# Will this change to a Trainium2 kernel pass its check?

The kernel runs 3 model parts in a row (whispe, codegen350, persimmon) on the 8 cores of one Trainium2 chip. It is written with Tile and Bass and kept as a source tree under src/, which a build step joins into one file. The check builds it, runs it in the instruction-level simulator with the race detector on, and compares the outputs with a reference. The source before the change passes.

## The change

~~~diff
--- a/src/codegen350/order.py
+++ b/src/codegen350/order.py
@@ -15,7 +15,8 @@
     heads(K, 0)
     K.pool.wait_ge(*quadnorm.arrived(K, 4))
     before.deal(K, 2)
-    fuse.chunk(K, 2)
+    for k in (2, 3, 4):
+        fuse.chunk(K, k)
     heads(K, 1)
     before_out.send(K, 0)
     before_out.send(K, 1)
@@ -30,7 +31,7 @@
     ffn.gelu(K, 1, 1)
     K.act.preload_act_table_set("exp_and_others")
     K.pe.wait_ge(S.ve, 2)
-    scores.maxima_row(K, HEADS, 3, 1)
+    scores.maxima_row(K, HEADS, 3, 1, on_dve=True)
     ffn.hidden(K, 1, 0, 0)
     qkv.wait_heads(K)
     softmax.piece(K, HEADS, 3, 1, 0)
@@ -56,13 +57,12 @@
     softmax.piece(K, HEADS, 4, 0, 0)
     softmax.piece(K, HEADS, 4, 0, 1)
     before_out.add(K, 2)
-    for k in (3, 4):
-        fuse.chunk(K, k)
     K.pool.wait_ge(S.r_p[3][1], exchange.HERE)
     before_out.send(K, 2)
     softmax.values(K, HEADS, 4, 0, 0)
     softmax.values(K, HEADS, 4, 0, 1)
     ffn.mixed(K, 0)
+    fuse.chunk(K, 5)
     ffn.hidden(K, 0, 0, 0)
     ffn.hidden(K, 0, 0, 1)
     out.add(K, 1)
@@ -77,7 +77,7 @@
     quadnorm.turn(K, 5, 2)
     for T in range(2):
         ffn.down(K, 0, 1, T)
-    for k in (5, 6, 7):
+    for k in (6, 7):
         fuse.chunk(K, k)
     K.pool.wait_ge(*quadnorm.arrived(K, 5))
     for n in range(2):
--- a/src/common/scores.py
+++ b/src/common/scores.py
@@ -31,7 +31,7 @@
     K.dve.wait_ge(S.sc, u - 3)
     i = 2 * h + T
     K.dve.tensor_reduce(out=m.mcol[:, r % 2, i : i + 1], in_=out[:, 0 : A.keys], axis=AX.X, op=ALU.max, negate=True).then_inc(S.mx, 1)
-def maxima_row(K, A, r, b, bank=None):
+def maxima_row(K, A, r, b, bank=None, on_dve=False):
     S, m, n = K.sem, K.mem, A.piece0[r]
     out = m.bank(4 + n % 2 if bank is None else bank).bitcast(BF)[64:65, 0:512]
     K.pe.wait_ge(S.mx, 4 * r + 4)
@@ -40,6 +40,7 @@
     for i in range(4):
         ins = K.pe.transpose(out[:, 128 * i : 128 * i + 128], m.mcol[:, r % 2, i : i + 1], m.ident[:])
     ins.then_inc(S.mr, 1)
-    K.act.wait_ge(S.mr, r + 1)
-    K.act.copy(out=m.qa[64:65, :, block(b)], in_=out.rearrange("o (h q) -> o h q", h=2)).then_inc(S.mq, 1)
+    eng = K.dve if on_dve else K.act
+    eng.wait_ge(S.mr, r + 1)
+    (K.dve.tensor_copy if on_dve else K.act.copy)(out=m.qa[64:65, :, block(b)], in_=out.rearrange("o (h q) -> o h q", h=2)).then_inc(S.mq, 1)
 
--- a/src/persimmon/loads.py
+++ b/src/persimmon/loads.py
@@ -1,7 +1,8 @@
 from src.common.kit import row
 from src.common.stream import gated
 from src.persimmon.config import DOWN
-BEHIND = {4: "r_p11", 8: "r_h3", 11: "r_h4", 25: "r_p31", 28: "r_h5"}
+BACKGROUND = 13
+BEHIND = {13: "r_h4", 28: "r_h5"}
 def loads(K):
     S, m, w = K.sem, K.mem, lambda n: K.ins["persimmon_" + n]
     wu = w("w_up").rearrange("(f j p u) n -> p (f j) u n", f=2, j=4, u=2)
--- a/src/persimmon/order.py
+++ b/src/persimmon/order.py
@@ -4,8 +4,10 @@
 from src.persimmon import ffn, fuse, out
 def layer(K):
     fuse.bias_rows(K)
+    K.pe.wait_ge(K.sem.hs, 6)
+    consts.warm(K, 20, 6)
     fuse.bias_sum(K)
-    consts.warm(K, 24, 0)
+    consts.warm(K, 8, 6)
     for m in range(8):
         ffn.up(K, m)
         if m % 2:
--- a/src/schedule.py
+++ b/src/schedule.py
@@ -23,7 +23,9 @@
     stream.stream(K, first.load("wo2"), whispe_weights[2:])
     stream.stream(K, first.load("xq0"), first_loads.own_tokens(K))
     stream.stream(K, second.load("wq"), second_loads.loads(K))
-    stream.stream(K, third.load("wu0"), third_loads.loads(K))
+    last_weights, at = third_loads.loads(K), third_loads.BACKGROUND
+    stream.stream(K, third.load("wu0"), last_weights[:at], depth=2)
+    stream.stream(K, third.load("wu0") + at, last_weights[at:])
     K.sp.wait_ge(*quadnorm.arrived(K, 5))
     landed_rows(K, K.sp, (0, 1), K.sem.got0)
 def finish(K):
--- a/src/whispe/order.py
+++ b/src/whispe/order.py
@@ -91,9 +91,12 @@
     for step, *what in steps:
         step(*what)
 def blocks(K):
+    K.pe.wait_ge(K.sem.tq4, 2)
+    consts.warm(K, 10, 0)
     oproj.turn(K, 1)
+    consts.warm(K, 5, 0)
     oproj.project(K, 1)
-    K.pe.wait_ge(K.sem.tq4, 2)
+    consts.warm(K, 14, 0)
     for m in range(4):
         ffn.up(K, 0, m)
         if m == 0:
@@ -117,10 +120,10 @@
             fuse.chunk(K, m // 2)
     tables.widen(K)
     ffn.down_first(K, 1)
+    pieces(K, 1)
+    deal(K, 1)
     out.add(K, 0)
     next_norm.read(K, 0)
-    pieces(K, 1)
-    deal(K, 1)
     quadnorm.combine(K, 3)
     next_norm.finish(K, 0)
     fuse.columns(K)
~~~

## Review

The diff moves fuse.chunk in src/codegen350/order.py: chunks 3 and 4 join chunk 2 ahead of heads(K, 1), and chunk 5 goes ahead of ffn.hidden(K, 0, 0, 0). It also moves one maxima_row copy to K.dve. Which calls stand around those points in the whole order, and what does the file import as fuse, scores and ffn?

~~~text
$ cat -n src/codegen350/order.py | sed -n '1,80p'
1	from src.codegen350 import ffn, out, qkv
2	from src.codegen350.config import HEADS
3	from src.common import exchange, quadnorm, scores, softmax
4	from src.persimmon import fuse
5	from src.persimmon import norm as next_norm
6	from src.whispe import order as before
7	from src.whispe import out as before_out
8	def layer(K):
9	    S = K.sem
10	    ffn.up(K, 0, 0)
11	    ffn.gelu(K, 0, 0)
12	    quadnorm.turn(K, 4, 1)
13	    ffn.up(K, 0, 1)
14	    ffn.gelu(K, 0, 1)
15	    heads(K, 0)
16	    K.pool.wait_ge(*quadnorm.arrived(K, 4))
17	    before.deal(K, 2)
18	    fuse.chunk(K, 2)
19	    heads(K, 1)
20	    before_out.send(K, 0)
21	    before_out.send(K, 1)
22	    ffn.up(K, 1, 0)
23	    ffn.gelu(K, 1, 0)
24	    K.pe.wait_ge(S.rr, 4)
25	    K.pe.wait_ge(S.ev, 6)
26	    K.pe.wait_ge(S.hs, 5)
27	    scores.score_half(K, HEADS, 3, 1, 0, banks=(5, 6))
28	    scores.score_half(K, HEADS, 3, 1, 1, after=12)
29	    ffn.up(K, 1, 1)
30	    ffn.gelu(K, 1, 1)
31	    K.act.preload_act_table_set("exp_and_others")
32	    K.pe.wait_ge(S.ve, 2)
33	    scores.maxima_row(K, HEADS, 3, 1)
34	    ffn.hidden(K, 1, 0, 0)
35	    qkv.wait_heads(K)
36	    softmax.piece(K, HEADS, 3, 1, 0)
37	    softmax.piece(K, HEADS, 3, 1, 1)
38	    ffn.hidden(K, 1, 1, 0)
39	    softmax.values(K, HEADS, 3, 1, 0)
40	    softmax.piece(K, HEADS, 3, 1, 2)
41	    ffn.hidden(K, 1, 0, 1)
42	    softmax.values(K, HEADS, 3, 1, 1)
43	    softmax.piece(K, HEADS, 3, 1, 3)
44	    ffn.hidden(K, 1, 1, 1)
45	    softmax.values(K, HEADS, 3, 1, 2)
46	    softmax.values(K, HEADS, 3, 1, 3)
47	    ffn.mixed(K, 1)
48	    scores.score_half(K, HEADS, 4, 0, 0, banks=(5, 6))
49	    ffn.turn_mix(K, 1)
50	    scores.score_half(K, HEADS, 4, 0, 1, banks=(5, 6))
51	    for n in range(2):
52	        for T in range(2):
53	            ffn.down(K, 1, n, T)
54	        ffn.deal(K, 1, n)
55	    scores.maxima_row(K, HEADS, 4, 0)
56	    softmax.piece(K, HEADS, 4, 0, 0)
57	    softmax.piece(K, HEADS, 4, 0, 1)
58	    before_out.add(K, 2)
59	    for k in (3, 4):
60	        fuse.chunk(K, k)
61	    K.pool.wait_ge(S.r_p[3][1], exchange.HERE)
62	    before_out.send(K, 2)
63	    softmax.values(K, HEADS, 4, 0, 0)
64	    softmax.values(K, HEADS, 4, 0, 1)
65	    ffn.mixed(K, 0)
66	    ffn.hidden(K, 0, 0, 0)
67	    ffn.hidden(K, 0, 0, 1)
68	    out.add(K, 1)
69	    next_norm.read(K)
70	    ffn.turn_mix(K, 0)
71	    ffn.hidden(K, 0, 1, 0)
72	    quadnorm.combine(K, 5)
73	    next_norm.finish(K)
74	    ffn.hidden(K, 0, 1, 1)
75	    ffn.down(K, 0, 0, 0)
76	    ffn.down(K, 0, 0, 1)
77	    quadnorm.turn(K, 5, 2)
78	    for T in range(2):
79	        ffn.down(K, 0, 1, T)
80	    for k in (5, 6, 7):
~~~

The order shows fuse from src.persimmon, chunk 2 at line 18, chunks 3 and 4 at lines 59-60, and chunks 5 to 7 from line 80. The hazards opened so far are the banks or tiles a chunk writes, and its waits on weights. In src/persimmon/fuse.py, which memory, engine and semaphores does chunk use, and what do bias_rows and bias_sum (src/persimmon/order.py hunk) wait for?

~~~text
$ cat -n src/persimmon/fuse.py | sed -n '1,60p'
1	from src.common.kit import ACT, ALU
2	from src.common.stream import landed
3	from src.persimmon.config import load
4	GAIN, BIAS, UP = 8, 16, 4
5	def chunk(K, c):
6	    S, m = K.sem, K.mem
7	    j, u = divmod(c, 2)
8	    K.act.wait_ge(*landed(K, load(f"wu{8 + c}")))
9	    if c >= 2:
10	        K.act.wait_ge(S.fu, c - 1)
11	    tmp = m.tmp3[:, c % 2, :]
12	    K.act.activation(out=tmp, in_=m.wu3[:, 8 + c, :], func=ACT.Copy, scale=m.colb[:, u, GAIN + 4 + j : GAIN + 5 + j]).then_inc(S.fa, 1)
13	    K.dve.wait_ge(*landed(K, load(f"wu{c}")))
14	    if c == 0:
15	        K.dve.wait_ge(S.zp, 3)
16	    K.dve.wait_ge(S.fa, c + 1)
17	    g0 = m.colb[:, u, GAIN + j : GAIN + j + 1]
18	    K.dve.scalar_tensor_tensor(out=m.w3[:, c, :], in0=m.wu3[:, c, :], scalar=g0, in1=tmp, op0=ALU.mult, op1=ALU.add).then_inc(S.fu, 1)
19	def columns(K):
20	    m = K.mem
21	    src = m.colb[:, 0:2, BIAS : BIAS + 8].rearrange("p u r -> p r u").unsqueeze(3).broadcast_to([128, 8, 2, 32])
22	    K.dve.tensor_copy(out=m.bcol[:].rearrange("p (r u) x -> p r u x", u=2), in_=src).then_inc(K.sem.bc, 1)
23	def bias_rows(K):
24	    S, m = K.sem, K.mem
25	    K.pe.wait_ge(S.bc, 1)
26	    K.pe.wait_ge(S.mq, 5)
27	    K.pe.wait_ge(S.ge, 20)
28	    for n in range(2):
29	        for s in range(4):
30	            for g in range(4):
31	                c = 4 * s + g
32	                if n == 0:
33	                    K.pe.wait_ge(*landed(K, load(f"wu{c}")))
34	                ins = K.pe.matmul(
35	                    m.bank(n)[32 * g : 32 * g + 32], lhsT=m.bcol[:, c, :], rhs=m.wu3[:, c, 512 * n : 512 * n + 512], start=s == 0, stop=s == 3
36	                )
37	        ins.then_inc(S.br, 1)
38	    for n in range(2):
39	        K.act.wait_ge(S.br, n + 1)
40	        K.act.copy(out=m.brow[:, 512 * n : 512 * n + 512], in_=m.bank(n)).then_inc(S.be, 1)
41	def bias_sum(K):
42	    S, m, out = K.sem, K.mem, K.mem.bank(7)[:, 0:8]
43	    K.pe.wait_ge(S.be, 2)
44	    for t in range(8):
45	        ins = K.pe.matmul(out[:, t : t + 1], lhsT=m.brow[:, 128 * t : 128 * t + 128], rhs=m.ones[:, 0:1], start=True, stop=True)
46	    ins.then_inc(S.bs, 1)
47	    K.dve.wait_ge(S.bs, 1)
48	    up = m.colb[:, 2:4, UP : UP + 4].rearrange("p v r -> p r v")
49	    K.dve.scalar_tensor_tensor(
50	        out=m.bup3[:].rearrange("p (r v) -> p r v", v=2), in0=out.rearrange("p (r v) -> p r v", v=2), scalar=1.0 / 32, in1=up, op0=ALU.mult, op1=ALU.add
51	    ).then_inc(S.bu, 1)
~~~

chunk waits on ACT for wu{8+c} and fu, and on DVE for wu{c} and fa; it writes tmp3 and w3. bias_sum writes bank 7 on PE after be 2, and DVE reads it after bs 1. The diff removes the gates 4, 8, 11 and 25 from BEHIND in src/persimmon/loads.py. What do these loads write, in which order, and how does BEHIND apply to them?

~~~text
$ cat -n src/persimmon/loads.py | sed -n '1,40p'
1	from src.common.kit import row
2	from src.common.stream import gated
3	from src.persimmon.config import DOWN
4	BEHIND = {4: "r_p11", 8: "r_h3", 11: "r_h4", 25: "r_p31", 28: "r_h5"}
5	def loads(K):
6	    S, m, w = K.sem, K.mem, lambda n: K.ins["persimmon_" + n]
7	    wu = w("w_up").rearrange("(f j p u) n -> p (f j) u n", f=2, j=4, u=2)
8	    wd = w("w_down").rearrange("(k p) n -> p k n", p=128)
9	    out = [
10	        *[(m.wu3[:, c], wu[:, c // 2, c % 2]) for low in range(8) for c in (low, low + 8)],
11	        *[
12	            (m.wd3[:, k, cols], wd[:, k, cols], (S.fu, 8) if k < 2 else (S.q, 9) if k < 6 else (S.zp, 3))
13	            for k in DOWN for cols in (slice(0, 1024), slice(1024, 2048))
14	        ],
15	        (m.bd3[:], row(w("b_down")), (S.dn, 12)),
16	    ]
17	    return gated(K, out, BEHIND)
~~~

The chunk hazards lie in w3, wu3 and tmp3, those of the maxima row in qa and its PSUM bank, and those of consts.warm in its bank; the added warm calls pass 6 or 0. Where over src/ are the third layer's tiles placed (w3, wu3, tmp3, brow), where are def warm, def stream, gated and landed, and who touches the semaphores mq, hs and tq4?

~~~text
$ grep -rnE '\b(w3|wu3|tmp3|wd3)\b *=|"(w3|wu3|tmp3|wd3|wup3|qa|brow)"|def (warm|stream|gated|landed|load)\b|S\.mq\b|sem\.mq\b|\.hs\b|\.tq4\b|"tq4"|consts\.warm' src
src/common/arena.py:17:A2, _ = lay(BASE, ("tmp3", [128, 2, 1024], BF), ("wide", [128, 2, 4, 128], BF))
src/common/arena.py:18:A3, END_A3 = lay(BASE, ("wd3", [128, 8, 2048], BF))
src/common/arena.py:22:    ("w3", [128, 8, 1024], BF),
src/common/arena.py:24:    ("relu3", [128, 4, 256], F32), ("bd3", [1, 2048], BF), ("brow", [128, 1024], BF),
src/common/arena.py:31:D, END_D = lay(END_C, ("wu3", [128, 16, 1024], BF))
src/common/arena.py:42:    ("qn", [128, 768], BF), ("kn", [128, 768], BF), ("qa", [128, 2, 768], BF), ("ka", [128, 2, 768], BF), ("v", [128, 6, 2, 65], BF),
src/common/arena.py:52:assert A3["wd3"][2] + 6 * 4096 <= A["wq1"][2]
src/common/stream.py:3:def stream(K, first, loads, depth=RING):
src/common/stream.py:13:def gated(K, loads, behind):
src/common/stream.py:17:def landed(K, k):
src/common/consts.py:38:def warm(K, n, bank):
src/common/vectors.py:36:        K.act.copy(out=m.tableq[:, a : a + 2, :], in_=m.bank(a, 2).rearrange("p (a c) -> p a c", a=2)[:, :, 0:256]).then_inc(S.tq4, 1)
src/common/fold.py:7:        K.pe.wait_ge(S.hs, f + 3 if f < 3 else f + 2)
src/common/quadnorm.py:47:    K.act.copy(out=m.hT[:, q, :], in_=out).then_inc(S.hs, 1)
src/common/quadnorm.py:48:    K.pool.wait_ge(S.hs, q + 1)
src/common/scores.py:44:    K.act.copy(out=m.qa[64:65, :, block(b)], in_=out.rearrange("o (h q) -> o h q", h=2)).then_inc(S.mq, 1)
src/common/softmax.py:7:        K.pe.wait_ge(S.mq, r + 1)
src/whispe/config.py:6:def load(name):
src/whispe/order.py:10:    consts.warm(K, 44, 6)
src/whispe/order.py:16:    consts.warm(K, 12, 6)
src/whispe/order.py:43:    consts.warm(K, 4, 6)
src/whispe/order.py:46:    consts.warm(K, 7, 6)
src/whispe/order.py:96:    K.pe.wait_ge(K.sem.tq4, 2)
src/whispe/oproj.py:16:        K.pe.wait_ge(S.mq, 2)
src/whispe/oproj.py:20:        K.pe.wait_ge(S.hs, 1)
src/whispe/oproj.py:47:    quadnorm.finish(K, b, m.z[:, b, :], m.tableq[:, 0, :], m.tableq[:, 1, :], tables=(K.sem.tq4, 2))
src/persimmon/fuse.py:26:    K.pe.wait_ge(S.mq, 5)
src/persimmon/config.py:9:def load(name):
src/persimmon/order.py:8:    consts.warm(K, 24, 0)
src/persimmon/out.py:11:        K.pe.wait_ge(S.hs, 6)
src/build.py:158:def load(name):
src/codegen350/config.py:10:def load(name):
src/codegen350/tables.py:19:    K.pe.wait_ge(S.hs, 3)
src/codegen350/order.py:26:    K.pe.wait_ge(S.hs, 5)
src/codegen350/ffn.py:35:        for name in ("wo", "wd0", "wd1", "wd2", "wd3"):
~~~

loads.py writes wu3 chunks low and low + 8, then wd3 with its own conditions (fu 8, q 9, zp 3); the gated names r_* are read from BEHIND. The grep placed tmp3 and wd3 at BASE, w3 and wu3 in arena.py, and hs, mq and tq4 increments at quadnorm.py:47, scores.py:44 and vectors.py:36. In src/common/arena.py, which tiles share the bytes of wu3, w3 and tmp3?

~~~text
$ cat -n src/common/arena.py | sed -n '1,80p'
1	from math import prod
2	from concourse import mybir
3	from src.common.kit import BF, F32
4	BASE, TOP = 16512, 229344
5	def lay(at, *rows):
6	    plan = {}
7	    for name, shape, dtype in rows:
8	        plan[name] = (shape, dtype, at)
9	        at += (prod(shape[1:]) * (4 if dtype == F32 else 2) + 31) // 32 * 32
10	    return plan, at
11	A, END_A = lay(
12	    BASE,
13	    ("x", [128, 6, 1024], BF), ("h1", [128, 8, 768], BF),
14	    ("wq1", [128, 8, 128], BF), ("wk1", [128, 8, 128], BF), ("wv1", [128, 8, 128], BF),
15	    ("bv1", [1, 128], BF), ("bo1", [1, 1024], BF),
16	)
17	A2, _ = lay(BASE, ("tmp3", [128, 2, 1024], BF), ("wide", [128, 2, 4, 128], BF))
18	A3, END_A3 = lay(BASE, ("wd3", [128, 8, 2048], BF))
19	B, END_B = lay(END_A, ("wo1", [128, 8, 1024], BF), ("wu1", [128, 8, 512], BF), ("wd1", [128, 4, 1024], BF))
20	B2, END_B2 = lay(
21	    END_A,
22	    ("w3", [128, 8, 1024], BF),
23	    ("turn_q", [128, 2, 256], BF), ("turn_1", [128, 2, 256], F32), ("turn_2", [128, 2, 256], F32), ("turn_v", [128, 256], BF),
24	    ("relu3", [128, 4, 256], F32), ("bd3", [1, 2048], BF), ("brow", [128, 1024], BF),
25	)
26	C, END_C = lay(
27	    END_B,
28	    ("wq2", [128, 8, 128], BF), ("wk2", [128, 8, 128], BF), ("wv2", [128, 8, 128], BF),
29	    ("wo2", [128, 1024], BF), ("wu2", [128, 8, 512], BF), ("wd2", [128, 4, 1024], BF),
30	)
31	D, END_D = lay(END_C, ("wu3", [128, 16, 1024], BF))
32	E, END_E = lay(
33	    END_D,
34	    ("ident", [128, 128], BF), ("ones", [128, 128], BF), ("sel", [128, 2, 32], BF),
35	    ("quad", [128, 4, 32], F32), ("mask_qk", [128, 128], BF), ("mask_kq", [128, 128], BF),
36	    ("swap", [128, 128], BF), ("s16", [128, 16], F32), ("s32", [128, 32], F32), ("half", [128, 1], F32),
37	    ("veca", [9, 256], BF), ("vecb", [24, 256], BF), ("cola", [128, 4, 9], F32), ("colb", [128, 4, 24], F32),
38	    ("bd12", [33, 1024], BF),
39	    ("vecq", [128, 256], BF), ("spread", [128, 128], BF), ("tableq", [128, 4, 256], BF),
40	    ("cos", [128, 512], BF), ("sin", [128, 512], BF), ("rcos", [128, 4, 16], BF), ("rsin", [128, 4, 16], BF),
41	    ("stat1", [128, 6, 2, 6], F32), ("mv1", [128, 6, 2], F32), ("rstd1", [128, 6], F32),
42	    ("qn", [128, 768], BF), ("kn", [128, 768], BF), ("qa", [128, 2, 768], BF), ("ka", [128, 2, 768], BF), ("v", [128, 6, 2, 65], BF),
43	    ("mcol", [128, 2, 4], BF), ("mpart", [128, 2, 2], BF), ("pT", [128, 4, 2, 256], BF), ("rsum", [128, 4], F32),
44	    ("mix", [128, 5, 2, 128], BF), ("mixT", [128, 2, 256], BF), ("mixg", [32, 3, 8, 128], BF), ("mixgT", [128, 2, 8, 32], BF), ("xq", [128, 3, 256], BF), ("z", [128, 3, 256], F32),
45	    ("stat", [128, 6, 6], F32), ("mv", [128, 6, 2], F32), ("var", [128, 6], F32), ("rstd", [128, 6], F32),
46	    ("cent", [128, 2, 256], F32), ("hq", [128, 2, 256], BF), ("hT", [128, 6, 256], BF),
47	    ("every", [128, 3, 8, 256], BF), ("hid", [128, 2, 4, 256], BF), ("part", [128, 2, 2, 1024], BF), ("pe", [128, 3, 2, 1024], BF),
48	    ("y", [128, 5, 256], BF), ("y3", [128, 4, 128], BF),
49	)
50	E1, _ = lay(E["mixg"][2], ("bcol", [128, 16, 32], BF), ("bup3", [128, 8], F32))
51	PRELUDE = ("s16", "s32")
52	assert A3["wd3"][2] + 6 * 4096 <= A["wq1"][2]
53	assert END_A3 <= END_A and END_B2 <= END_B and END_E <= TOP, (END_A3 - END_A, END_B2 - END_B, END_E - TOP)
54	class Arena:
55	    def __init__(self, nc, stack):
56	        stack.enter_context(nc.sbuf_tensor("arena", [128, TOP - BASE], mybir.dt.uint8))
57	        self.psum = stack.enter_context(nc.psum_tensor("banks", [128, 8 * 512], F32))
58	        self.placed = []
59	        for plan in (A, A2, A3, B, B2, C, D, E, E1):
60	            for name, (shape, dtype, at) in plan.items():
61	                t = nc.alloc_sbuf_tensor_at(name, shape, dtype, offset=at)
62	                setattr(self, name, t)
63	                if name not in PRELUDE:
64	                    self.placed.append(t)
65	    def bank(self, i, n=1):
66	        return self.psum[:, 512 * i : 512 * (i + n)]
~~~

In arena.py wu3 is alone in its region D; w3 starts at END_A like wo1, and tmp3 starts at BASE like x and wd3, whose k < 2 loads wait fu 8. The schedule hunk splits the stream: depth 2 for the first 13 loads, the default depth from wu0 + 13 on. In src/common/stream.py, which semaphore and count does each load increment, what does depth make the queue wait for, and how are gates applied by index?

~~~text
$ cat -n src/common/stream.py | sed -n '1,40p'
1	from src.common.exchange import HERE
2	from src.common.sems import RING
3	def stream(K, first, loads, depth=RING):
4	    ring = K.sem.ring
5	    for k, (dst, src, *gates) in enumerate(loads, first):
6	        for gate in gates:
7	            K.sp.wait_ge(*gate)
8	        if k >= RING:
9	            K.sp.wait_ge(ring[k % RING], 16 * (k // RING))
10	        if k >= depth and depth < RING:
11	            K.sp.wait_ge(ring[(k - depth) % RING], 16 * ((k - depth) // RING + 1))
12	        K.sp.dma_start(out=dst, in_=src).then_inc(ring[k % RING], 16)
13	def gated(K, loads, behind):
14	    for at, name in behind.items():
15	        loads[at] = (*loads[at], (getattr(K.sem, name), HERE))
16	    return loads
17	def landed(K, k):
18	    return K.sem.ring[k % RING], 16 * (k // RING + 1)
19	def by_chunk(ap):
20	    return ap.rearrange("(j p u) n -> p j u n", j=4, u=2)
21	def chunked(t):
22	    return t.rearrange("p (j u) n -> p j u n", u=2)
~~~

stream.py: load k increments ring[k % RING] by 16, and depth adds a wait on load k - depth; gates are added per index. Open: bank 0 and 6 under warm, mq from two engines, and out.add with next_norm.read behind pieces and deal. In src/whispe/order.py, what stands around blocks and around the moved calls, and which banks do they name?

~~~text
$ cat -n src/whispe/order.py | sed -n '56,135p'
56	        softmax.piece(K, HEADS, n // 6, n // 6, n % 6)
57	    def values(n):
58	        softmax.values(K, HEADS, n // 6, n // 6, n % 6)
59	    def unit(r, T, h):
60	        scores.score_unit(K, HEADS, r, r, T, h)
61	    def row(r, bank=None):
62	        scores.maxima_row(K, HEADS, r, r, bank=bank)
63	    def mix(b):
64	        if b == 0:
65	            exchange.wait_hello(K)
66	        oproj.deal_mix(K, b)
67	    def norm():
68	        quadnorm.combine(K, 0)
69	        oproj.finish(K, 0)
70	    steps = [
71	        (piece, 0), (piece, 1),
72	        (values, 0), (piece, 2), (unit, 1, 1, 0),
73	        (values, 1), (piece, 3), (unit, 1, 1, 1),
74	        (values, 2), (piece, 4), (unit, 2, 0, 0),
75	        (values, 3), (piece, 5), (K.pe.wait_ge, S.colv, 2), (row, 1, 7),
76	        (values, 4), (values, 5), (mix, 0),
77	        (piece, 6), (piece, 7), (unit, 2, 0, 1),
78	        (piece, 8), (unit, 2, 1, 0), (values, 6),
79	        (values, 7), (piece, 9), (unit, 2, 1, 1),
80	        (values, 8), (piece, 10),
81	        (values, 9), (piece, 11), (oproj.turn, K, 0),
82	        (values, 10), (row, 2), (vectors.quad_tables, K),
83	        (values, 11), (mix, 1), (oproj.project, K, 0),
84	        (piece, 12), (piece, 13),
85	        (piece, 14), (norm,), (values, 12),
86	        (values, 13), (piece, 15),
87	        (values, 14), (piece, 16),
88	        (values, 15), (piece, 17), (quadnorm.turn, K, 0, 0),
89	        (values, 16), (values, 17), (mix, 2),
90	    ]
91	    for step, *what in steps:
92	        step(*what)
93	def blocks(K):
94	    oproj.turn(K, 1)
95	    oproj.project(K, 1)
96	    K.pe.wait_ge(K.sem.tq4, 2)
97	    for m in range(4):
98	        ffn.up(K, 0, m)
99	        if m == 0:
100	            quadnorm.combine(K, 1)
101	            oproj.finish(K, 1)
102	        if m == 2:
103	            quadnorm.turn(K, 1, 1)
104	            oproj.turn(K, 2)
105	        if m == 3:
106	            oproj.project(K, 2)
107	    ffn.down_first(K, 0)
108	    quadnorm.combine(K, 2)
109	    oproj.finish(K, 2)
110	    pieces(K, 0)
111	    deal(K, 0)
112	    for m in range(4):
113	        ffn.up(K, 1, m)
114	        if m == 0:
115	            quadnorm.turn(K, 2, 2)
116	        if m % 2:
117	            fuse.chunk(K, m // 2)
118	    tables.widen(K)
119	    ffn.down_first(K, 1)
120	    out.add(K, 0)
121	    next_norm.read(K, 0)
122	    pieces(K, 1)
123	    deal(K, 1)
124	    quadnorm.combine(K, 3)
125	    next_norm.finish(K, 0)
126	    fuse.columns(K)
127	    for m in range(4):
128	        ffn.up(K, 2, m)
129	        if m == 0:
130	            tables.turn(K)
131	        if m == 1:
132	            quadnorm.turn(K, 3, 0)
133	    ffn.down_first(K, 2)
134	    out.add(K, 1)
135	    next_norm.read(K, 1)
~~~

order.py places pieces 12 to 17 (r 2, PE wait mq 3 in softmax.py:7) ahead of r 3, so PE orders mq increments across ACT and DVE up to that point; it named bank 7 at line 75. The banks under the warm calls are still open. Where in src/ do bank( and banks= occur, showing which functions write or read banks 0 and 6 near those calls?

~~~text
$ grep -rnE 'bank\(|banks=\(|bank = |free' src
src/common/arena.py:65:    def bank(self, i, n=1):
src/common/consts.py:40:        K.pe.matmul(K.mem.bank(bank)[:, 0:128], lhsT=K.mem.ident[:], rhs=K.mem.ident[:], start=True, stop=True)
src/common/vectors.py:17:    out = K.mem.bank(7).bitcast(BF)
src/common/vectors.py:33:        K.pe.matmul(m.bank(a)[:, 0:256], lhsT=m.spread[rows_of(a)][0:4], rhs=m.vecq[rows_of(a)][0:4], start=True, stop=True).then_inc(S.tp4, 1)
src/common/vectors.py:36:        K.act.copy(out=m.tableq[:, a : a + 2, :], in_=m.bank(a, 2).rearrange("p (a c) -> p a c", a=2)[:, :, 0:256]).then_inc(S.tq4, 1)
src/common/fold.py:4:    S, m, out = K.sem, K.mem, K.mem.bank(6)[:, 0:256]
src/common/fold.py:19:    K.dve.tensor_tensor(out=m.y[:, f, :], in0=m.bank(6)[:, 0:256], in1=residual, op=ALU.add).then_inc(S.yq, 1)
src/common/quadnorm.py:4:def chain_bank(K, q):
src/common/quadnorm.py:5:    return K.mem.bank(7 if q in (0, 2) else 6)
src/common/quadnorm.py:16:    K.pe.matmul(chain_bank(K, q)[:, 256:258], lhsT=m.quad[:].rearrange("k j t -> k (j t)"), rhs=m.mv[:, q, :], start=True, stop=True).then_inc(S.cmo, 1)
src/common/quadnorm.py:19:    mom = chain_bank(K, q)[:, 256:258]
src/common/quadnorm.py:41:    out = chain_bank(K, q).bitcast(BF)[:, 640:896]
src/common/ffn.py:4:    return K.mem.bank(t % 4 // 2)[:, 256 * (t % 2) : 256 * (t % 2) + 256]
src/common/ffn.py:6:    return K.mem.bank(d - 14 if d in (14, 15) else 2 + d % 4)
src/common/scores.py:6:    out = [m.bank(banks[h], 2 if A.keys > 512 else 1) for h in range(2)]
src/common/scores.py:26:    q0, out = 256 * b + 128 * T, m.bank(A.score_banks[h], 2)
src/common/scores.py:36:    out = m.bank(4 + n % 2 if bank is None else bank).bitcast(BF)[64:65, 0:512]
src/common/softmax.py:5:    bank = m.bank(4 + n % 2)
src/common/softmax.py:24:    bank = m.bank(A.mix_bank)
src/common/softmax.py:41:    rows = m.bank(A.mix_bank)[:, 0:260].rearrange("q (g c) -> q g c", g=4)
src/whispe/config.py:4:HEADS = Attention(keys=768, causal=False, piece0={0: 0, 1: 6, 2: 12}, score_banks=(0, 2), mix_bank=6)
src/whispe/norm_in.py:23:    return K.mem.bank(2 * (b % 2), 2).bitcast(BF).rearrange("p (c t) -> p c t", c=8)
src/whispe/first_scores.py:14:                m.bank(BANKS[T][h])[:, 0 : k1 - k0], lhsT=m.qn[heads(h), 128 * T : 128 * T + 128], rhs=m.kn[heads(h), k0:k1], start=True, stop=True
src/whispe/qkv.py:6:    return K.mem.bank(4 + b % 2)
src/whispe/qkv.py:8:    return K.mem.bank(6 + b % 2)[:, 0:256]
src/whispe/oproj.py:14:    out = quadnorm.chain_bank(K, b).bitcast(BF)[:, 640:896]
src/whispe/oproj.py:28:    S, m, out = K.sem, K.mem, quadnorm.chain_bank(K, b)[:, 0:256]
src/persimmon/fuse.py:35:                    m.bank(n)[32 * g : 32 * g + 32], lhsT=m.bcol[:, c, :], rhs=m.wu3[:, c, 512 * n : 512 * n + 512], start=s == 0, stop=s == 3
src/persimmon/fuse.py:40:        K.act.copy(out=m.brow[:, 512 * n : 512 * n + 512], in_=m.bank(n)).then_inc(S.be, 1)
src/persimmon/fuse.py:42:    S, m, out = K.sem, K.mem, K.mem.bank(7)[:, 0:8]
src/persimmon/out.py:8:    S, m, out = K.sem, K.mem, K.mem.bank(6 + n % 2)[:, 0:128]
src/codegen350/config.py:6:HEADS = Attention(keys=512, causal=True, piece0={3: 18, 4: 22}, score_banks=(2, 3), mix_bank=7)
src/codegen350/tables.py:17:    out = m.bank(7).bitcast(BF)
src/codegen350/order.py:27:    scores.score_half(K, HEADS, 3, 1, 0, banks=(5, 6))
src/codegen350/order.py:48:    scores.score_half(K, HEADS, 4, 0, 0, banks=(5, 6))
src/codegen350/order.py:50:    scores.score_half(K, HEADS, 4, 0, 1, banks=(5, 6))
src/codegen350/ffn.py:21:    out = m.bank(HEADS.mix_bank).bitcast(BF)[:, 640:896]
src/codegen350/qkv.py:20:        ins = K.pe.matmul(m.bank(BANK[x])[:, 0:256], lhsT=w[:, c, :], rhs=quadnorm.gathered(K, b, c), start=c == 0, stop=c == CHUNKS - 1)
src/codegen350/qkv.py:25:    src = m.bank(BANK[x])[:, 0:256]
src/codegen350/qkv.py:42:    swapped = m.bank(BANK[x])[:, 256:512]
(41 lines in all)
~~~

The grep closed bank 0 at the first whispe warm (vectors.py:36 reads it before tq4 2) and showed chain_bank(5) and fold on bank 6; ffn.py:4 and 6 put both up and down d 14, 15 in banks 0 and 1. Since mq 4 no longer comes from ACT behind gelu, which waits in src/common/ffn.py order the down matmuls into banks 0 and 1 behind ACT reads?

~~~text
$ cat -n src/common/ffn.py | sed -n '1,60p'
1	from src.common.exchange import deal_rows
2	from src.common.kit import ACT, halves_first
3	def slot_of(K, t):
4	    return K.mem.bank(t % 4 // 2)[:, 256 * (t % 2) : 256 * (t % 2) + 256]
5	def bank_of(K, d):
6	    return K.mem.bank(d - 14 if d in (14, 15) else 2 + d % 4)
7	def up(K, t, m, weight, chunks, rhs):
8	    S = K.sem
9	    if t >= 4 and t % 2 == 0:
10	        K.pe.wait_ge(S.ge, t - 2)
11	    for c in range(chunks):
12	        ins = K.pe.matmul(slot_of(K, t), lhsT=weight[:, c, 128 * m : 128 * m + 128], rhs=rhs(c), start=c == 0, stop=c == chunks - 1)
13	    ins.then_inc(S.up, 1)
14	def gelu(K, t, bias, hid):
15	    K.act.wait_ge(K.sem.up, t + 2 - t % 2)
16	    K.act.activation(out=halves_first(hid), in_=slot_of(K, t), func=ACT.Gelu_apprx_tanh, bias=bias).then_inc(K.sem.ge, 1)
17	def down(K, i, n, T, terms, start=True, stop=True):
18	    S, d = K.sem, 4 * i + 2 * n + T
19	    e = d // 2
20	    if e >= 2 and start:
21	        K.pe.wait_ge((S.ea, S.ev)[T], e - 1)
22	    for k, (l, r) in enumerate(terms):
23	        ins = K.pe.matmul(
24	            bank_of(K, d), lhsT=l[:, 128 * T : 128 * T + 128], rhs=r[:, 512 * n : 512 * n + 512],
25	            start=start and k == 0, stop=stop and k == len(terms) - 1,
26	        )
27	    if stop:
28	        ins.then_inc(S.dn, 1)
29	def keep(K, i, n, T, dst, sent=()):
30	    S, d = K.sem, 4 * i + 2 * n + T
31	    eng = (K.act, K.dve)[T]
32	    for gate in sent:
33	        eng.wait_ge(*gate)
34	    eng.wait_ge(S.dn, d + 1)
35	    (K.act.copy if T == 0 else K.dve.tensor_copy)(out=dst, in_=bank_of(K, d)).then_inc((S.ea, S.ev)[T], 1)
36	def deal(K, i, n, dst, src, arrival, sent):
37	    S, e = K.sem, 2 * i + n
38	    K.pool.wait_ge(S.ea, e + 1)
39	    K.pool.wait_ge(S.ev, e + 1)
40	    deal_rows(K, dst, src, arrival, sent)
~~~

In common/ffn.py, down waits only on ea or ev at e - 1, not on ge, though d 14 and 15 go to banks 0 and 1, where up's tiles are read by ACT gelu. Before, the ACT copy for r 3 sat behind gelu(1, 1), so mq 4 implied ge 20. Does src/codegen350/ffn.py make hidden, mixed or down wait for ge before d 14 and 15?

~~~text
$ cat -n src/codegen350/ffn.py | sed -n '1,60p'
1	from src.codegen350.config import CHUNKS, HEADS, ROUND, load
2	from src.common import ffn, quadnorm
3	from src.common.softmax import mix
4	from src.common.kit import BF, halves_first
5	from src.common.stream import landed
6	NUMBER = {(b, pair): 12 + 4 * b + 2 * pair for b in range(2) for pair in range(2)}
7	def up(K, b, pair, tiles=(0, 1)):
8	    if (b, pair) == (0, 0):
9	        K.pe.wait_ge(*quadnorm.arrived(K, 3))
10	        for j in range(4):
11	            K.pe.wait_ge(*landed(K, load(f"wu{j}")))
12	    for e in tiles:
13	        ffn.up(K, NUMBER[b, pair] + e, 2 * pair + e, K.mem.wu2, CHUNKS, lambda c: quadnorm.gathered(K, b, c))
14	def gelu(K, b, pair):
15	    K.act.wait_ge(K.sem.dn, 12)
16	    for e in range(2):
17	        m = 2 * pair + e
18	        ffn.gelu(K, NUMBER[b, pair] + e, K.mem.colb[:, 2 + e, 2 + pair : 3 + pair], K.mem.hid[:, b, m, :])
19	def turn_mix(K, b):
20	    S, m, r = K.sem, K.mem, ROUND[b]
21	    out = m.bank(HEADS.mix_bank).bitcast(BF)[:, 640:896]
22	    K.pe.wait_ge(S.mix, r + 1)
23	    for T in range(2):
24	        ins = K.pe.transpose(out[:, 128 * T : 128 * T + 128], m.mix[:, r, T, :], m.ident[:])
25	    ins.then_inc(S.mt, 1)
26	    K.act.wait_ge(S.mt, r + 1)
27	    K.act.copy(out=halves_first(m.mixT[:, b, :]), in_=out.rearrange("q (s T p) -> q s T p", s=8, T=2)).then_inc(S.mg, 1)
28	def mixed(K, b):
29	    mix(K, HEADS, ROUND[b], b)
30	def terms(K, b):
31	    return [(K.mem.hid[:, b, k, :], K.mem.wd2[:, k, :]) for k in range(4)], [(K.mem.mixT[:, b, :], K.mem.wo2)]
32	def hidden(K, b, n, pair):
33	    i, rows = ROUND[b], terms(K, b)[0]
34	    if (i, n, pair) == (3, 0, 0):
35	        for name in ("wo", "wd0", "wd1", "wd2", "wd3"):
36	            K.pe.wait_ge(*landed(K, load(name)))
37	    if (i, n, pair) == (3, 1, 0):
38	        K.pe.wait_ge(K.sem.ge, 20)
39	    if (i, n, pair) == (4, 1, 0):
40	        K.pe.wait_ge(K.sem.ex, 24)
41	    K.pe.wait_ge(K.sem.ge, NUMBER[b, pair] + 2)
42	    for T in range(2):
43	        ffn.down(K, i, n, T, rows[2 * pair : 2 * pair + 2], start=pair == 0, stop=False)
44	def down(K, b, n, T):
45	    S, mem, i = K.sem, K.mem, ROUND[b]
46	    if (n, T) == (0, 0):
47	        K.pe.wait_ge(S.mg, i + 1)
48	    ffn.down(K, i, n, T, terms(K, b)[1], start=False)
49	    sent = [((S.sent_p0, 64), (S.sent_p1, 32))[b]] if n == 0 else []
50	    ffn.keep(K, i, n, T, mem.part[:, b, T, 512 * n : 512 * n + 512], sent)
51	def deal(K, b, n):
52	    S, mem, i, half = K.sem, K.mem, ROUND[b], slice(512 * n, 512 * n + 512)
53	    ffn.deal(K, i, n, mem.pe[:, b, :, half], mem.part[:, b, :, half], S.r_p[i][n], (S.sent_p0, S.sent_p1)[b])
~~~

hidden for d 14, 15 waits ge 20 itself (codegen350/ffn.py:37-38), so the ACT to DVE copy opens nothing there. Still open: a fold on bank 6 (fold.py:4, 19) against persimmon's warm in bank 6, who increments ve before the DVE wait on mr, and the moved out.add. Where over src/ are out.add, fold, ve, yq and layer, and pieces or read defined?

~~~text
$ grep -rnE '\bout\.add\(|fold\.|def (add|fold|pieces|deal|read|send)\b|S\.ve\b|\.yq\b|\.layer\(|fuse\.bias|arrived\(K, 5\)|bank_of|out\.(rows|turn|down|final)' src
src/schedule.py:27:    K.sp.wait_ge(*quadnorm.arrived(K, 5))
src/schedule.py:49:        codegen350.layer(K)
src/schedule.py:50:        persimmon.layer(K)
src/common/fold.py:3:def fold(K, f, slot, at):
src/common/fold.py:6:        K.pe.wait_ge(S.yq, f)
src/common/fold.py:19:    K.dve.tensor_tensor(out=m.y[:, f, :], in0=m.bank(6)[:, 0:256], in1=residual, op=ALU.add).then_inc(S.yq, 1)
src/common/fold.py:21:    K.pool.wait_ge(K.sem.yq, f + 1)
src/common/quadnorm.py:6:def read(K, q, src):
src/common/ffn.py:5:def bank_of(K, d):
src/common/ffn.py:24:            bank_of(K, d), lhsT=l[:, 128 * T : 128 * T + 128], rhs=r[:, 512 * n : 512 * n + 512],
src/common/ffn.py:35:    (K.act.copy if T == 0 else K.dve.tensor_copy)(out=dst, in_=bank_of(K, d)).then_inc((S.ea, S.ev)[T], 1)
src/common/ffn.py:36:def deal(K, i, n, dst, src, arrival, sent):
src/whispe/order.py:120:    out.add(K, 0)
src/whispe/order.py:134:    out.add(K, 1)
src/whispe/order.py:139:def pieces(K, b):
src/whispe/order.py:142:def deal(K, b):
src/whispe/ffn.py:36:def deal(K, b, n):
src/whispe/out.py:3:def add(K, b):
src/whispe/out.py:4:    fold.fold(K, b, b, 0)
src/whispe/out.py:6:    fold.output_rows(K, b, K.mem.z[:, b, :])
src/whispe/out.py:7:def send(K, b):
src/whispe/out.py:8:    fold.send_rows(K, b, K.y0[block(b), :] if b < 2 else K.y0b[:, :])
src/persimmon/norm.py:3:def read(K):
src/persimmon/norm.py:4:    K.dve.wait_ge(K.sem.yq, ROWS + 1)
src/persimmon/order.py:6:    fuse.bias_rows(K)
src/persimmon/order.py:7:    fuse.bias_sum(K)
src/persimmon/order.py:23:                out.add(K, n - 2)
src/persimmon/order.py:29:        out.add(K, n)
src/persimmon/ffn.py:12:        K.pe.wait_ge(*quadnorm.arrived(K, 5))
src/persimmon/out.py:7:def add(K, n):
src/persimmon/out.py:10:        K.pe.wait_ge(S.yq, 5)
src/persimmon/out.py:27:def send(K, n):
src/build.py:29:            out.add(n.name)
src/build.py:36:                out.add(n.id)
src/build.py:38:                out.add(n.name)
src/codegen350/norm.py:2:def read(K, b):
src/codegen350/norm.py:3:    K.dve.wait_ge(K.sem.yq, b + 1)
src/codegen350/order.py:32:    K.pe.wait_ge(S.ve, 2)
src/codegen350/order.py:68:    out.add(K, 1)
src/codegen350/order.py:82:    K.pool.wait_ge(*quadnorm.arrived(K, 5))
(48 lines in all)
~~~

The lines shown placed persimmon.layer after codegen350.layer, but they did not show where fold 4 is called, who increments ve, or the definition lines cut from the list. Since fold 4 writes bank 6 and fold.py:7 makes it wait hs 6, is it called before or after the warm lines in persimmon/order.py, and which lines increment ve?

~~~text
$ grep -rnE '\bve\b|before_out|[^_]before\.|fold\.fold\(|^    out\.add|next_norm\.|quadnorm\.turn\(K, 5|ffn\.keep\(|ROWS\b.*=|^    for n in range\(2\)|warm\(K' src
src/common/consts.py:38:def warm(K, n, bank):
src/common/fold.py:10:    for n in range(2):
src/common/sems.py:11:    rq sw t2 r1 rr vt vtt ve
src/whispe/order.py:10:    consts.warm(K, 44, 6)
src/whispe/order.py:16:    consts.warm(K, 12, 6)
src/whispe/order.py:43:    consts.warm(K, 4, 6)
src/whispe/order.py:46:    consts.warm(K, 7, 6)
src/whispe/order.py:120:    out.add(K, 0)
src/whispe/order.py:121:    next_norm.read(K, 0)
src/whispe/order.py:125:    next_norm.finish(K, 0)
src/whispe/order.py:134:    out.add(K, 1)
src/whispe/order.py:135:    next_norm.read(K, 1)
src/whispe/order.py:138:    next_norm.finish(K, 1)
src/whispe/order.py:143:    for n in range(2):
src/whispe/ffn.py:35:    ffn.keep(K, b, n, T, mem.part[:, b % 2, T, 512 * n : 512 * n + 512], sent)
src/whispe/out.py:4:    fold.fold(K, b, b, 0)
src/persimmon/fuse.py:28:    for n in range(2):
src/persimmon/fuse.py:38:    for n in range(2):
src/persimmon/norm.py:2:ROWS = 3
src/persimmon/order.py:1:from src.codegen350 import out as before_out
src/persimmon/order.py:8:    consts.warm(K, 24, 0)
src/persimmon/order.py:15:            before_out.add(K, 0)
src/persimmon/order.py:16:            before_out.send(K, 0)
src/persimmon/ffn.py:48:    ffn.keep(K, BLOCK, n, T, part[:, T, cols], sent)
src/persimmon/out.py:19:        K.pe.matmul(out[rows_of(j)], lhsT=m.ident[:, rows_of(src)], rhs=m.y[:, ROWS, quarter(j % 2, 128)], start=False, stop=False)
src/codegen350/order.py:7:from src.whispe import out as before_out
src/codegen350/order.py:17:    before.deal(K, 2)
src/codegen350/order.py:20:    before_out.send(K, 0)
src/codegen350/order.py:21:    before_out.send(K, 1)
src/codegen350/order.py:32:    K.pe.wait_ge(S.ve, 2)
src/codegen350/order.py:51:    for n in range(2):
src/codegen350/order.py:58:    before_out.add(K, 2)
src/codegen350/order.py:62:    before_out.send(K, 2)
src/codegen350/order.py:68:    out.add(K, 1)
src/codegen350/order.py:69:    next_norm.read(K)
src/codegen350/order.py:73:    next_norm.finish(K)
src/codegen350/order.py:77:    quadnorm.turn(K, 5, 2)
src/codegen350/order.py:83:    for n in range(2):
src/codegen350/ffn.py:50:    ffn.keep(K, i, n, T, mem.part[:, b, T, 512 * n : 512 * n + 512], sent)
src/codegen350/qkv.py:13:    before = {(0, V): (S.ea, 6), (0, Q): (S.ea, 5), (0, KEYS): (S.ev, 5), (1, V): (S.ve, 1), (1, Q): (S.r1, 1), (1, KEYS): (S.r1, 2)}
(42 lines in all)
~~~

The last lines showed fold 4's caller, before_out.add(K, 0) at persimmon/order.py:15, below the warm at line 8. They showed ve declared and waited at qkv.py:13 (ve 1), but no increment line, so that remains weighed as open and likely safe. Does the run on 8 cores confirm a pass?

## Verdict

1. The change moves fuse chunks 3 to 5 earlier, puts the r 3 maxima copy on DVE, loosens load gates, adds warm matmuls and delays out.add(0).
2. Weightiest risk: mq no longer follows gelu(1, 1) on ACT. codegen350/ffn.py:37-41 makes hidden wait ge 20 before d 14 and 15, which lie in banks 0 and 1 (common/ffn.py:4-6). Closed.
3. mq from two engines: PE waits r + 1 in softmax.py:7 before the next row's transposes, so increments of r 2, 3 and 4 stay ordered.
4. Loads: wu3 is alone in region D (arena.py:31). The wd3 loads keep fu 8, q 9 and zp 3 and still follow r_h4. Depth waits in stream.py:9-11 have one source each. Chunks 3 to 5 need loads up to index 11, now ungated.
5. w3 covers wo1, guarded by zp 3 in chunk 0 and DVE order; tmp3 halves alternate behind fu.
6. Whispe warm in bank 0 follows tq4 2, after vectors.py:36 read it; project uses chain_bank(1), bank 6.
7. Persimmon warm in bank 6 follows hs 6, incremented after the chain 5 read; fold 4 comes later at persimmon/order.py:15. The bank 0 warm taken out here already stood behind be 2 in bias_sum, after both brow copies.
8. Open, weighed likely safe: the increment of ve, the bodies of pieces and deal around the moved out.add, and the second_loads gates.

Forecast: passes.

## The check

~~~text
tile_stack_whispe_codegen350_persimmon.py: 40 modules, 1503 lines
Relative error of output 0 in the simulator: 3.332e-03
Relative error of output 1 in the simulator: 4.742e-03
Relative error of output 2 in the simulator: 5.692e-03
1 passed
~~~

## What the pass rests on

The run passed, so the forecast held; the output did not show which guard carried it. The PE wait for ge 20 in codegen350/ffn.py:37-38 is the candidate, since mq 4 now comes from DVE. Does softmax.piece for pieces 18 and 19 in src/common/softmax.py wait on any ACT work after gelu(1, 1), which would order d 15 in bank 1 without it?

~~~text
$ cat -n src/common/softmax.py | sed -n '1,50p'
1	from src.common.kit import ACT, ALU
2	SCALE = 0.125
3	def piece(K, A, r, b, k):
4	    S, m, n, f = K.sem, K.mem, A.piece0[r] + k, A.first(b, k)
5	    bank = m.bank(4 + n % 2)
6	    if k == 0:
7	        K.pe.wait_ge(S.mq, r + 1)
8	    if n >= 2:
9	        K.pe.wait_ge(S.ex, n - 1)
10	    diagonal = A.causal and 128 * k >= 256 * b
11	    for h in range(2):
12	        at = 256 * h + f
13	        ins = K.pe.matmul(bank[:, at : 256 * h + 256], lhsT=m.ka[:, h, 128 * k : 128 * k + 128], rhs=m.qa[:, h, 256 * b + f : 256 * b + 256], start=True, stop=not diagonal)
14	        if diagonal:
15	            ins = K.pe.matmul(bank[:, at : at + 128], lhsT=m.ident[:], rhs=m.mask_kq[:], start=False, stop=True)
16	    ins.then_inc(S.s2, 1)
17	    K.act.wait_ge(S.s2, n + 1)
18	    if n >= 4:
19	        K.act.wait_ge(S.av, n - 3)
20	    both = bank.rearrange("k (h q) -> k h q", h=2)
21	    K.act.activation(out=m.pT[:, n % 4, :, f:256], in_=both[:, :, f:256], func=ACT.Exp, scale=SCALE).then_inc(S.ex, 1)
22	def values(K, A, r, b, k):
23	    S, m, n = K.sem, K.mem, A.piece0[r] + k
24	    bank = m.bank(A.mix_bank)
25	    K.pe.wait_ge(S.ex, n + 1)
26	    if k == 0 and r:
27	        K.pe.wait_ge(S.mix, r)
28	        if r == 4:
29	            K.pe.wait_ge(S.mg, 4)
30	    for T in range(2):
31	        if A.causal and 128 * k >= 256 * b + 128 * (T + 1):
32	            continue
33	        for h in range(2):
34	            ins = K.pe.matmul(
35	                bank[:, 65 * (2 * T + h) : 65 * (2 * T + h) + 65], lhsT=m.pT[:, n % 4, h, 128 * T : 128 * T + 128], rhs=m.v[:, k, h, :],
36	                start=(k, T, h) == (0, 0, 0), stop=k == A.chunks(b) - 1, skip_group_check=True,
37	            )
38	    ins.then_inc(S.av, 1)
39	def mix(K, A, r, b):
40	    S, m = K.sem, K.mem
41	    rows = m.bank(A.mix_bank)[:, 0:260].rearrange("q (g c) -> q g c", g=4)
42	    K.dve.wait_ge(S.av, A.piece0[r] + A.chunks(b))
43	    K.dve.reciprocal(out=m.rsum[:].unsqueeze(2), in_=rows[:, :, 64:65]).then_inc(S.rs, 1)
44	    K.dve.wait_ge(S.rs, r + 1)
45	    out = m.mix[:, r].rearrange("q T (h c) -> q (T h) c", h=2)
46	    K.dve.tensor_tensor(out=out, in0=rows[:, :, 0:64], in1=m.rsum[:].unsqueeze(2).broadcast_to([128, 4, 64]), op=ALU.mult).then_inc(S.mix, 1)
~~~

codegen350/order.py:35 calls qkv.wait_heads between the r 3 maxima row and hidden(K, 1, 1, 0), and the earlier lines did not show its waits. In src/codegen350/qkv.py, which semaphores does wait_heads wait for, and which engine increments them?

~~~text
$ grep -rnE 'def |wait_ge|then_inc|K\.act|K\.dve' src/codegen350/qkv.py
9:def projected(b, x):
11:def project(K, b, x):
14:    K.pe.wait_ge(*before[b, x])
16:        K.pe.wait_ge(*quadnorm.arrived(K, 3 + b))
18:    K.pe.wait_ge(*landed(K, load(("wq", "wk", "wv")[x])))
21:    ins.then_inc(S.q, 1)
22:def take(K, b, x):
24:    K.act.wait_ge(S.q, projected(b, x))
28:            K.act.wait_ge(S.vtt, 1)
29:        K.act.copy(out=m.turn_v[:], in_=src).then_inc(S.vt, 1)
32:        K.act.wait_ge(S.sw, x + 1)
33:        K.act.wait_ge(S.t2, T0 + x + 1)
34:    K.act.copy(out=m.turn_q[:, x, :], in_=src).then_inc(S.rq, 1)
35:def rotate(K, b, x):
38:        K.pool.wait_ge(S.colv, 3)
39:        K.dve.wait_ge(S.colv, 3)
41:        K.pool.wait_ge(S.aug, AUG0 + 4)
43:    K.pe.wait_ge(S.rq, n + 1)
44:    K.pe.matmul(swapped, lhsT=m.swap[:], rhs=m.turn_q[:, x, :], start=True, stop=True).then_inc(S.sw, 1)
45:    K.pool.wait_ge(S.rq, n + 1)
46:    K.pool.tensor_tensor(out=m.turn_2[:, x, :], in0=m.turn_q[:, x, :], in1=m.cos[:, block(b)], op=ALU.mult).then_inc(S.t2, 1)
47:    K.dve.wait_ge(S.sw, n + 1)
48:    K.dve.tensor_tensor(out=m.turn_1[:, x, :], in0=swapped, in1=m.sin[:, block(b)], op=ALU.mult).then_inc(S.r1, 1)
49:    K.dve.wait_ge(S.r1, n + 1)
50:    K.dve.wait_ge(S.t2, T0 + n + 1)
51:    K.dve.tensor_tensor(out=(m.qn, m.kn)[x][:, block(b)], in0=m.turn_1[:, x, :], in1=m.turn_2[:, x, :], op=ALU.add).then_inc(S.rr, 1)
52:def split(K, b):
54:    K.pool.wait_ge(S.t2, T0 + 2 * b + 2)
56:        K.pool.wait_ge(S.rr, 2 * b + x + 1)
58:            K.pool.tensor_copy(out=dst[0:64, h, block(b)], in_=src[heads(h), block(b)]).then_inc(S.aug, 1)
59:def turn_values(K, b):
62:    K.pe.wait_ge(S.vt, b + 1)
65:    ins.then_inc(S.vtt, 1)
66:    K.act.wait_ge(S.vtt, b + 1)
67:    K.act.copy(out=m.v[:, 2 * b : 2 * b + 2, :, 0:64], in_=out.rearrange("p (T h c) -> p T h c", T=2, h=2)).then_inc(S.ve, 1)
68:def wait_heads(K):
69:    K.pe.wait_ge(K.sem.aug, AUG0 + 8)
~~~

softmax.py:7-9 makes pieces 18 and 19 wait mq 4, ex 17 and ex 18, so no exponential behind gelu(1, 1) is waited for, and qkv.py:68-69 shows wait_heads waiting aug, incremented by Pool at line 58. The ge 20 wait is left for d 15. Does the race detector report bank 1 when that wait is taken away?

With the r 3 copy on DVE, mq 4 no longer tells PE that ACT has passed gelu(1, 1). The wait for ge 20 at codegen350/ffn.py:37-38 keeps down d 15 (bank 1) behind the ACT reads of up tiles 18 and 19, also in bank 1. Without it, hidden(K, 1, 1, 0) waits for ge 18 at line 41, which covers tiles up to 17, and pieces 18 and 19 wait for earlier exponentials. The PE write and the ACT gelu read then lack an order, and the detector should report a data race.

~~~diff
--- a/src/codegen350/ffn.py
+++ b/src/codegen350/ffn.py
@@ -34,8 +34,6 @@
     if (i, n, pair) == (3, 0, 0):
         for name in ("wo", "wd0", "wd1", "wd2", "wd3"):
             K.pe.wait_ge(*landed(K, load(name)))
-    if (i, n, pair) == (3, 1, 0):
-        K.pe.wait_ge(K.sem.ge, 20)
     if (i, n, pair) == (4, 1, 0):
         K.pe.wait_ge(K.sem.ex, 24)
     K.pe.wait_ge(K.sem.ge, NUMBER[b, pair] + 2)
~~~

Data race: the race detector should report a RaceCondition between the PE matmul of d 15 from hidden(K, 1, 1, 0) and the ACT gelu read of tile 18 or 19 in PSUM bank 1.

~~~text
tile_stack_whispe_codegen350_persimmon.py: 40 modules, 1501 lines
E   concourse.bass_interp.WorkerRaceCondition: Worker process crashed during simulation: 1 (exit code 1), 2 (exit code 1), 3 (exit code 1), 4 (exit code 1), 5 (exit code 1), 6 (exit code 1), 7 (exit code 1), 8 (exit code 1)
E   Worker 1 raised bass_rust.PsumBankConflict: PSUM bank conflict (core 0): PE WRITE(banks) and the earlier Activation READ(banks) both use PSUM bank 1, partitions 0-31, and nothing orders them: the earlier instruction is Activation instruction #101 and engine PE is only synchronized with Activation instructions through #99. Two engines may not access one 2048-byte PSUM bank within the same 32-partition quadrant at the same time, reads included and whether or not their bytes overlap (here partitions 0-127 on Activation and 0-127 on PE): the bank is one single-ported RAM per partition and the hardware does not arbitrate. On trn2 the NEFF runs to completion and NRT reports TRAINIUM_NC_ERROR_TYPE_PSUM_COLLISION (NRT_EXEC_COMPLETED_WITH_ERR, code 1004), a colliding read can return corrupted data and a colliding Activation or DVE write is mostly dropped; measured for every pairing of a PE write, an Activation read or write and a DVE read or write in one block, clean across quadrants and across banks. Order the two with a semaphore wait, or put them on different banks. (neuron-cc's schedu
E   Prior Instruction I-2764 : ACT Activation wait:S[up]>=20 out=[dt.bfloat16@timed_kernel/hid_170_set+1792:[[2048, 128], [16, 8], [128, 2], [1, 16]]] in=[dt.float32@banks_set+768:[[4096, 128], [1, 256]], dt.float32@timed_kernel/colb_135_set+75:[[96, 128], [1, 1]], 1, 0] func=ActivationFunctionType.Gelu_apprx_tanh  update:S[ge]++1 layer=timed_kernel
E   Current Instruction I-2806 :  PE Matmult wait:S[ev]>=6 out=[dt.float32@banks_set+512:[[4096, 128], [1, 512]]] in=[dt.bfloat16@timed_kernel/wd2_120_set+512:[[4096, 128], [1, 512]], dt.bfloat16@timed_kernel/hid_170_set+1152:[[2048, 128], [1, 128]]] start_tensor_calc=True stop_tensor_calc=False tile_size=(128, 128) tile_position=(0, 0)  layer=timed_kernel
E   Prior READ AP: PhysicalAccessPattern(ap=[[4096, 128], [1, 256]], offset=768, dtype=dt.float32, dynamic_ap_info=None, memref='banks', memsetref='banks_set', shape_register=None, bass_ap=None)
E   Current WRITE AP: PhysicalAccessPattern(ap=[[4096, 128], [1, 512]], offset=512, dtype=dt.float32, dynamic_ap_info=None, memref='banks', memsetref='banks_set', shape_register=None, bass_ap=None)
E   Prior Instruction Traceback:
E     File "test_sim_stack_whispe_codegen350_persimmon.py", line 1161, in test_tile_stack_whispe_codegen350_persimmon
E       _rtest()
E     File "test_sim_stack_whispe_codegen350_persimmon.py", line 867, in test_tile_stack_whispe_codegen350_persimmon
E       _ret = tile_stack_whispe_codegen350_persimmon_kernel(tc, ins, outs)
E     File "src/main.py:24, in tile_stack_whispe_codegen350_persimmon_kernel
E       schedule__layers(K)
E     File "src/schedule.py:51, in schedule__layers
E       codegen350_order__layer(K)
E     File "src/codegen350/order.py:31, in codegen350_order__layer
E       codegen350_ffn__gelu(K, 1, 1)
E     File "src/codegen350/ffn.py:18, in codegen350_ffn__gelu
E       common_ffn__gelu(K, codegen350_ffn__NUMBER[b, pair] + e, K.mem.colb[:, 2 + e, 2 + pair : 3 + pair], K.mem.hid[:, b, m, :])
E     File "src/common/ffn.py:16, in common_ffn__gelu
E       K.act.activation(out=common_kit__halves_first(hid), in_=common_ffn__slot_of(K, t), func=common_kit__ACT.Gelu_apprx_tanh, bias=bias).then_inc(K.sem.ge, 1)
E   Current Instruction Traceback:
E     File "test_sim_stack_whispe_codegen350_persimmon.py", line 1161, in test_tile_stack_whispe_codegen350_persimmon
E       _rtest()
E     File "test_sim_stack_whispe_codegen350_persimmon.py", line 867, in test_tile_stack_whispe_codegen350_persimmon
E       _ret = tile_stack_whispe_codegen350_persimmon_kernel(tc, ins, outs)
E     File "src/main.py:24, in tile_stack_whispe_codegen350_persimmon_kernel
E       schedule__layers(K)
E     File "src/schedule.py:51, in schedule__layers
E       codegen350_order__layer(K)
E     File "src/codegen350/order.py:39, in codegen350_order__layer
E       codegen350_ffn__hidden(K, 1, 1, 0)
E     File "src/codegen350/ffn.py:41, in codegen350_ffn__hidden
E       common_ffn__down(K, i, n, T, rows[2 * pair : 2 * pair + 2], start=pair == 0, stop=False)
E     File "src/common/ffn.py:23, in common_ffn__down
E       ins = K.pe.matmul(
E   (The other workers' errors are in this exception's `raised`, and on stderr.)
1 failed
~~~

## Why

The change moves the r 3 copy in maxima_row from ACT to DVE, so mq 4 no longer comes from the engine that runs gelu(K, 1, 1). In src/codegen350/ffn.py, hidden(K, 1, 1, 0) itself waits for ge 20 before down d 15 enters PSUM bank 1, where that gelu reads up tile 19. The changed kernel passed; without that wait it failed on this pair, with PE synchronized with ACT through #99 and the gelu at #101. No run took the wait from the source before, and none isolates the other parts of the diff. The try foresaw engines and bank and spoke of a RaceCondition; worker 1 raised PsumBankConflict, under WorkerRaceCondition. With ge 20 awaited before d 15 the kernel passed before and after the change; without that wait the changed kernel failed.

Read before the verdict: src/codegen350/order.py:1-80, src/persimmon/fuse.py:1-60, src/persimmon/loads.py:1-40, src/common/arena.py:1-80, src/common/stream.py:1-40, src/whispe/order.py:56-135, src/common/ffn.py:1-60, src/codegen350/ffn.py:1-60.
